# Will this change to a Trainium2 kernel pass its check?

The kernel runs 3 model parts in a row (ditl, santa, persimmon) on the 8 cores of one Trainium2 chip. It is written with Tile and Bass and kept as a source tree under src/, which a build step joins into one file. The check builds it, runs it in the instruction-level simulator with the race detector on, and compares the outputs with a reference. The source before the change passes.

## The change

~~~diff
--- a/src/common/loom.py
+++ b/src/common/loom.py
@@ -1,18 +1,31 @@
-from collections import deque
+from dataclasses import dataclass
 WARM_FROM = 2.0
+@dataclass
+class Entry:
+    scope: str
+    work: object
+    after: tuple
 class Loom:
     def __init__(self, nc, warm):
-        self.nc, self.warm, self.backlog, self.reached, self.clock = nc, warm, deque(), {}, 0.0
+        self.nc, self.warm, self.backlog, self.reached, self.clock = nc, warm, [], {}, 0.0
         self.last_copy = None
-    def later(self, scope, work):
-        self.backlog.append((scope, work))
-    def _piece(self):
-        scope, work = self.backlog[0]
-        with self.nc.named_scope(scope):
-            item = next(work, None)
+    def later(self, scope, work, after=(), low=False):
+        entry = Entry(scope, work, after)
+        at = len(self.backlog) if low else sum(not e.low for e in self.backlog)
+        entry.low = low
+        self.backlog.insert(at, entry)
+    def _due(self, entry):
+        mark, us = entry.after or (None, 0)
+        return mark is None or mark in self.reached and self.clock >= self.reached[mark] + us
+    def _piece(self, force=False):
+        entry = next((e for e in self.backlog if self._due(e)), self.backlog[0] if force and self.backlog else None)
+        if entry is None:
+            return None
+        with self.nc.named_scope(entry.scope):
+            item = next(entry.work, None)
         if item is None:
-            self.backlog.popleft()
-            self.reached[scope] = self.clock
+            self.backlog.remove(entry)
+            self.reached[entry.scope] = self.clock
             return 0.0
         if isinstance(item, str):
             self.reached[item] = self.clock
@@ -20,22 +33,27 @@
         self.clock += item
         return item
     def space(self, us):
-        while us > 0 and self.backlog:
-            us -= self._piece()
+        while us > 0 and (piece := self._piece()) is not None:
+            us -= piece
         return us
     def fill(self, us):
         us = self.space(us)
+        if us > 0:
+            self.clock += us
         if us > WARM_FROM:
             self.warm(us - WARM_FROM / 2)
-            self.clock += us
-    def run(self, work, gap):
+    def spend(self, us):
+        self.clock += us
+    def run(self, work, gap, own=False):
         for item in work:
             if item == 0:
                 self.fill(gap)
+            elif own:
+                self.spend(item)
     def until(self, mark):
         while mark not in self.reached:
             assert self.backlog, f"nothing in the backlog reaches {mark}"
-            self._piece()
+            self._piece(force=True)
     def wait(self, mark, us):
         self.until(mark)
         self.fill(us - (self.clock - self.reached[mark]))
--- a/src/program.py
+++ b/src/program.py
@@ -13,8 +13,8 @@
         self.env, arena = env, env.arena
         self.pool = stack.enter_context(env.tc.tile_pool(name="small", bufs=1))
         banks = {
-            "s1": (0, 1, 2), "s2": (3, 4, 5), "work": (4, 5), "pv": (6,), "wide": (0, 1, 2, 3), "chain": (7,),
-            "late": (4, 5, 6, 7), "values": (6, 7), "early": (5,),
+            "s1": (0, 1, 2), "s2": (3, 4, 5), "work": (4, 5), "pv": (6,), "wide": (0, 1, 2), "chain": (7,),
+            "late": (4, 5, 6, 7), "values": (6, 7), "early": (5,), "own": (6, 3),
         }
         self.roles = {name: Banks(arena, firsts, name) for name, firsts in banks.items()}
         self.scratch = {
--- a/src/santa/run.py
+++ b/src/santa/run.py
@@ -1,3 +1,5 @@
+from itertools import chain
+from src.common.loom import braid
 from src.ditl import mlp as d_mlp
 from src.ditl.config import GROUPS as D_GROUPS
 from src.persimmon import attend as p_attend
@@ -38,23 +40,23 @@
             env.stream.wait_for(arrived)
             s_load.weight(env, "w_up")
             p_load.keys(env)
+            loom.reached["s.loads"] = loom.clock
         loom.later("s.attn", s_attend.attend(env, roles, p.pool, p.scratch["s"], load_rest))
-        for c in range(SEQS // CHUNK):
-            loom.later("p.keys", p_attend.flip_keys(env, roles["work"], c))
-        loom.later("s.up_bias", fold.up_bias(env, roles["work"], p.s_columns))
-    if name == "a":
+        p.flips = chain.from_iterable(p_attend.flip_keys(env, roles["work"], c) for c in range(SEQS // CHUNK))
+        loom.later("s.up_bias", fold.up_bias(env, roles["work"], p.s_columns), after=("s.attn", 0), low=True)
         loom.wait("s.attn.a", 7)
+        loom.later("s.o.b", s_out.project_out(env, roles["own"], p.s["b"]), after=("s.attn.b", 7))
     else:
         loom.until("s.o.b")
+        loom.until("s.up_bias")
 def output(p, name):
     env, loom, banks, g = p.env, p.env.loom, p.roles["chain"], p.s[name]
     if name == "a":
-        loom.run(s_out.project_out(env, banks, g), 0.5)
+        loom.run(s_out.project_out(env, banks, g), 0.5, own=True)
     else:
         loom.later("s.up.a", s_mlp.up(env, p.roles["wide"], p.plain, p.s["a"]))
     s_out.spread(env, banks, p.pool, p.s_columns, g)
     if name == "a":
-        loom.later("s.o.b", s_out.project_out(env, p.roles["work"], p.s["b"]))
         loom.until("s.o.b")
         return
     probe = env.nc.gpsimd.tensor_copy(env.take("s_probe")[:], env["s_h_b"][:1, 0, 0, :1])
@@ -65,7 +67,7 @@
 def up(p, name):
     env, loom, late = p.env, p.env.loom, p.roles["late"]
     if name == "a":
-        loom.later("s.up.b", s_mlp.up(env, p.roles["wide"], p.line, p.s["b"]))
+        loom.later("s.up.b", braid(s_mlp.up(env, p.roles["wide"], p.line, p.s["b"]), p.flips))
         env.fill(1)
         for i in range(2):
             d_mlp.write(env, late, D_GROUPS[i], i)
~~~

## Review

The diff adds an import of braid from src/common/loom.py and a p.flips chain, while its loom.py hunks show no braid. Where do braid, flip_keys, p.keys, s.o.b and the loom calls stand in src/?

~~~text
$ grep -rnE 'braid|flip_keys|p\.keys|p\.flips|s\.o\.b|loom\.|s\.up|s\.loads|up_bias|project_out' src
src/ditl/plan.py:46:    ("d_y_a", (P, 8, 48), BF16, "d.fin.a", "s.up.a", 195168),
src/ditl/plan.py:52:    ("d_y_b", (P, 8, 48), BF16, "d.fin.b", "s.up.a", 65536),
src/ditl/plan.py:61:    ("d_y_c", (P, 8, 32), BF16, "d.fin.b", "s.up.b", 104960),
src/ditl/plan.py:62:    ("d_yrows0", (48, 1024), BF16, "s.up.a", "s.up.b", 102912),
src/ditl/plan.py:63:    ("d_yrows1", (48, 1024), BF16, "s.up.a", "s.up.a", 44544),
src/ditl/plan.py:64:    ("d_every0", (P, 3, 1024), BF16, "s.out.b", "s.up.b", 48768),
src/ditl/plan.py:65:    ("d_every1", (P, 3, 1024), BF16, "s.out.b", "s.up.b", 54912),
src/ditl/run.py:5:from src.common.loom import braid
src/ditl/run.py:69:    env.loom.later("d.attn", d_attend.attend(env, p.roles, pool, p.scratch["d"]))
src/ditl/run.py:75:        loom.wait("d.attn.a", 9)
src/ditl/run.py:77:        loom.until("d.attn.c")
src/ditl/run.py:79:        loom.later("d.up.a", d_mlp.up(env, p.roles["wide"], p.plain, p.d["a"]))
src/ditl/run.py:85:    d_out.project_out(env, work, p.pool, g, load_rest if name == "bc" else lambda name: None)
src/ditl/run.py:87:        up_bias, w_up = p.d_columns.of(env, "ditl_b_up"), env["d_w_up"]
src/ditl/run.py:88:        modulation.bias_through(env, work, env["d_bias"][:, 3:7], lambda k, m: w_up[:, k, m * P : (m + 1) * P], 4, 3, up_bias)()
src/ditl/run.py:91:        env.loom.until("d.up.a")
src/ditl/run.py:96:    loom.later("d.down.a", braid(d_mlp.down(env, wide, p.d["a"]), p.folded, 2))
src/ditl/run.py:97:    loom.later("d.up.b", d_mlp.up(env, wide, p.plain, p.d["b"]))
src/ditl/run.py:98:    loom.later("d.down.b", d_mlp.down(env, wide, p.d["b"]))
src/ditl/run.py:100:        loom.later(f"d.up.{name}", d_mlp.up(env, wide, p.line, p.d[name]))
src/ditl/run.py:101:        loom.later(f"d.down.{name}", d_mlp.down(env, wide, p.d[name]))
src/ditl/out.py:8:def project_out(env, banks, pool, g, arrived=lambda name: None):
src/ditl/out.py:13:        env.loom.run(turn_rows(env, banks, mixed[:, :, at : at + part.own], f"d_mixed_{part.name}", rows, part.own), 0.3)
src/ditl/out.py:15:    arrived(env.loom.last_copy)
src/schedule.py:16:    "d.fin.b", "s.attn.a", "s.out.a", "s.attn.b", "s.out.b", "s.up.a", "s.up.b", "s.down.5", "p.qkv", "p.attn", "p.out", "s.down.2", "end",
src/schedule.py:30:        yield f"d.down.{name}", lambda: loom.wait(f"d.down.{name}", 8)
src/schedule.py:36:        yield f"s.up.{name}", lambda: santa.up(p, name)
src/schedule.py:40:    yield "p.out", lambda: loom.until(f"s.down.{DOWN_ORDER[-1]}")
src/common/loom.py:42:def braid(main, side, every=1):
src/common/env.py:22:        self.loom.fill(us)
src/common/attention.py:125:        env.loom.last_copy = copy(out[:, b : b + 8, :], ps[:]).ins.name
src/santa/mlp.py:13:        ps, bias = banks.next([P, g.cols]), env["s_up_bias"]
src/santa/plan.py:11:    ("s_up_bias", (P, 8), F32, "s.out.a", "s.up.b", 73344),
src/santa/plan.py:14:    ("s_w_up", (P, 16, 1024), BF16, "s.attn.a", "s.up.b", 121344),
src/santa/plan.py:28:    ("s_h_a", (P, 8, 16, 48), BF16, "d.fin.b", "s.up.a", 88576),
src/santa/plan.py:37:    ("s_ht_b", (P, 16, 48), BF16, "s.out.b", "s.up.b", 36864),
src/santa/plan.py:38:    ("s_h_b", (P, 8, 16, 48), BF16, "s.out.a", "s.up.b", 105472),
src/santa/plan.py:39:    ("s_hid_b", (P, 8, 384), BF16, "s.up.b", "p.qkv", 88576),
src/santa/plan.py:44:    ("s_mrow0", (P, 3, 256), BF16, "d.fin.b", "s.up.a", 191840),
src/santa/plan.py:45:    ("s_mrow1", (P, 3, 256), BF16, "d.fin.b", "s.up.a", 193376),
(71 lines in all)
~~~

The grep showed braid at src/common/loom.py:42 and 40 of 71 lines; the places of flip_keys and s.o.b lay beyond them. Following that line and the diff's loom.py hunks, what does braid yield and do, and how do _piece, fill and until work today?

~~~text
$ cat -n src/common/loom.py | sed -n '1,60p'
1	from collections import deque
2	WARM_FROM = 2.0
3	class Loom:
4	    def __init__(self, nc, warm):
5	        self.nc, self.warm, self.backlog, self.reached, self.clock = nc, warm, deque(), {}, 0.0
6	        self.last_copy = None
7	    def later(self, scope, work):
8	        self.backlog.append((scope, work))
9	    def _piece(self):
10	        scope, work = self.backlog[0]
11	        with self.nc.named_scope(scope):
12	            item = next(work, None)
13	        if item is None:
14	            self.backlog.popleft()
15	            self.reached[scope] = self.clock
16	            return 0.0
17	        if isinstance(item, str):
18	            self.reached[item] = self.clock
19	            return 0.0
20	        self.clock += item
21	        return item
22	    def space(self, us):
23	        while us > 0 and self.backlog:
24	            us -= self._piece()
25	        return us
26	    def fill(self, us):
27	        us = self.space(us)
28	        if us > WARM_FROM:
29	            self.warm(us - WARM_FROM / 2)
30	            self.clock += us
31	    def run(self, work, gap):
32	        for item in work:
33	            if item == 0:
34	                self.fill(gap)
35	    def until(self, mark):
36	        while mark not in self.reached:
37	            assert self.backlog, f"nothing in the backlog reaches {mark}"
38	            self._piece()
39	    def wait(self, mark, us):
40	        self.until(mark)
41	        self.fill(us - (self.clock - self.reached[mark]))
42	def braid(main, side, every=1):
43	    for i, item in enumerate(main):
44	        yield item
45	        if i % every == every - 1:
46	            extra = next(side, None)
47	            if extra is not None:
48	                yield extra
49	    yield from side
~~~

The grep also left src/santa/run.py unseen, and the diff edits src/santa/run.py. Following that hunk: in which order do attention, output and up call the loom, and where do they use chain, work and wide banks?

~~~text
$ cat -n src/santa/run.py | sed -n '1,80p'
1	from src.ditl import mlp as d_mlp
2	from src.ditl.config import GROUPS as D_GROUPS
3	from src.persimmon import attend as p_attend
4	from src.persimmon import load as p_load
5	from src.persimmon import out as p_out
6	from src.persimmon import rows as p_rows
7	from src.persimmon.config import CHUNK, SEQS
8	from src.program import EXP_AND_LN
9	from src.santa import attend as s_attend
10	from src.santa import fold, project
11	from src.santa import load as s_load
12	from src.santa import mlp as s_mlp
13	from src.santa import out as s_out
14	from src.santa.config import DOWN_ORDER
15	def enter(p, name):
16	    env, loom, work, pool, s = p.env, p.env.loom, p.roles["chain"], p.pool, p.s[name]
17	    if name == "a":
18	        for tile in ("s_k", "s_v", "s_q", "s_xf"):
19	            env.take(tile)
20	        env.nc.gpsimd.memset(env["s_v"][:, :, 128:129], 1.0)
21	    d_mlp.finish(env, work, pool, p.d[name])
22	    env.fill(0.5)
23	    project.spread(env, work, pool, s)
24	    project.residual(env, p.s_columns, s)
25	    if name == "a":
26	        project.bias_diagonals(env)
27	    project.keys_and_values(env, work, s)
28	    if name == "b":
29	        loom.until("d.down.c")
30	        d_mlp.finish(env, work, pool, p.d["c"])
31	    else:
32	        loom.later("s.q.a", project.queries(env, p.roles["wide"], s))
33	def attention(p, name):
34	    env, loom, roles = p.env, p.env.loom, p.roles
35	    if name == "a":
36	        env.nc.scalar.preload_act_table_set(EXP_AND_LN)
37	        def load_rest(arrived):
38	            env.stream.wait_for(arrived)
39	            s_load.weight(env, "w_up")
40	            p_load.keys(env)
41	        loom.later("s.attn", s_attend.attend(env, roles, p.pool, p.scratch["s"], load_rest))
42	        for c in range(SEQS // CHUNK):
43	            loom.later("p.keys", p_attend.flip_keys(env, roles["work"], c))
44	        loom.later("s.up_bias", fold.up_bias(env, roles["work"], p.s_columns))
45	    if name == "a":
46	        loom.wait("s.attn.a", 7)
47	    else:
48	        loom.until("s.o.b")
49	def output(p, name):
50	    env, loom, banks, g = p.env, p.env.loom, p.roles["chain"], p.s[name]
51	    if name == "a":
52	        loom.run(s_out.project_out(env, banks, g), 0.5)
53	    else:
54	        loom.later("s.up.a", s_mlp.up(env, p.roles["wide"], p.plain, p.s["a"]))
55	    s_out.spread(env, banks, p.pool, p.s_columns, g)
56	    if name == "a":
57	        loom.later("s.o.b", s_out.project_out(env, p.roles["work"], p.s["b"]))
58	        loom.until("s.o.b")
59	        return
60	    probe = env.nc.gpsimd.tensor_copy(env.take("s_probe")[:], env["s_h_b"][:1, 0, 0, :1])
61	    env.stream.wait_for(probe.ins.name)
62	    s_load.weight(env, "w_down")
63	    p_load.weights(env)
64	    p_load.tables(env)
65	def up(p, name):
66	    env, loom, late = p.env, p.env.loom, p.roles["late"]
67	    if name == "a":
68	        loom.later("s.up.b", s_mlp.up(env, p.roles["wide"], p.line, p.s["b"]))
69	        env.fill(1)
70	        for i in range(2):
71	            d_mlp.write(env, late, D_GROUPS[i], i)
72	            loom.space(8)
73	    else:
74	        loom.space(12)
75	        d_mlp.write(env, late, D_GROUPS[2], 2)
76	    loom.until(f"s.up.{name}")
77	    if name == "b":
78	        p_load.output_weights(env)
79	def first_down(p):
80	    env, loom, wide, work = p.env, p.env.loom, p.roles["wide"], p.roles["late"]
~~~

The lines showed braid alternating main and side and draining side last, and run.py lines 42-44 and 68-75: flips on work move beside d_mlp.write on late. Following the diff's flip_keys call, which tiles and banks does flip_keys use, and when does it yield?

~~~text
$ cat -n src/persimmon/attend.py | sed -n '1,60p'
1	from concourse import mybir
2	from src.common.env import ACT, ALU, BF16, F32
3	from src.common.geometry import P
4	from src.common.linear import cost
5	from src.persimmon.config import BLOCKS, CHUNK, FRAME, SCALE, SEQS
6	X = mybir.AxisListType.X
7	def flip_keys(env, banks, c):
8	    nc, rows, half = env.nc, env[f"p_keys{c}"], CHUNK // 2
9	    cols = env.take(f"p_keys{c}")
10	    halves = [banks.next([P, half, BLOCKS, P], BF16) for _ in range(2)]
11	    for b in range(CHUNK):
12	        for block in range(BLOCKS):
13	            nc.tensor.transpose(halves[b // half][:, b % half, block, :], rows[:, b, block, :], env["ident"][:])
14	    nc.vector.tensor_copy(cols[:, :half, :, :], halves[0][:])
15	    nc.scalar.copy(cols[:, half:, :, :], halves[1][:])
16	    yield cost(CHUNK * BLOCKS, P)
17	def pairs_of_q(env, banks):
18	    nc, out, v_cols = env.nc, env["p_q_pairs"], env.take("p_v_cols")
19	    for block in range(BLOCKS):
20	        at = slice(block * P, (block + 1) * P)
21	        ps = banks.next([P, 2, SEQS], BF16)
22	        nc.tensor.transpose(ps[:, 0, :], env["p_qk"][:, 0, at], env["ident"][:SEQS, :SEQS])
23	        nc.tensor.transpose(ps[:, 1, :], env["p_v_rows"][:, at], env["ident"][:SEQS, :SEQS])
24	        for h in range(2):
25	            rows = slice(64 * h, 64 * h + 64)
26	            nc.vector.tensor_copy(out[rows, block, h, :SEQS], ps[rows, 0, :])
27	        nc.vector.tensor_copy(v_cols[:, block, :], ps[:, 1, :])
28	def scores(env, banks, pool):
29	    nc, q, out = env.nc, env["p_q_pairs"], env["p_s_cols"]
30	    ps = banks.next([P, BLOCKS, 2, FRAME])
31	    for b in range(SEQS):
32	        for block in range(BLOCKS):
33	            keys = env[f"p_keys{b // CHUNK}"][:, b % CHUNK, block, :]
34	            nc.tensor.matmul(ps[:, block, :, b], lhsT=keys, rhs=q[:, block, :, b], start=True, stop=True)
35	    env.fill(0.4)
36	    nc.vector.tensor_copy(out[:, :, :, :SEQS], ps[:, :, :, :SEQS])
37	    prod = pool.tile([SEQS, 4, 64], F32, name="p_prod")
38	    qkv = env["p_qk"]
39	    nc.vector.tensor_mul(prod[:].rearrange("f h e -> f (h e)"), qkv[:, 0, :], qkv[:, 1, :])
40	    rows = pool.tile([SEQS, 4], F32, name="p_new_rows")
41	    nc.vector.tensor_reduce(rows[:], prod[:], axis=X, op=ALU.add)
42	    new = env["p_s_new"]
43	    for h in range(2):
44	        nc.vector.tensor_copy(new[64 * h : 64 * h + SEQS, :], rows[:].rearrange("f (c h) -> f h c", h=2)[:, h, :])
45	def softmax(env, banks, pool):
46	    nc, new = env.nc, env["p_s_new"]
47	    w_rows, w_cols = env.take("p_w_rows"), env.take("p_w_cols")
48	    ps = banks.next([P, BLOCKS, P])
49	    for block in range(BLOCKS):
50	        nc.tensor.transpose(ps[:, block, :], env["p_s_cols"][:, block, :, :].rearrange("s h f -> s (h f)"), env["ident_f32"][:])
51	    env.fill(0.6)
52	    top = pool.tile([P, BLOCKS], F32, name="p_top")
53	    nc.vector.tensor_reduce(top[:], ps[:], axis=X, op=ALU.max)
54	    nc.vector.tensor_max(top[:], top[:], new[:])
55	    nc.vector.tensor_scalar(top[:], top[:], -SCALE, None, ALU.mult)
56	    total = pool.tile([P, BLOCKS], F32, name="p_total")
57	    w_new = pool.tile([P, BLOCKS], F32, name="p_w_new")
58	    for block in range(BLOCKS):
59	        bias = top[:, block : block + 1]
60	        nc.scalar.activation(w_rows[:, block, :], ps[:, block, :], ACT.Exp, bias=bias, scale=SCALE, accum_out=total[:, block : block + 1])
~~~

flip_keys takes a second tile named p_keys{c}, asks two banks at line 10 and emits transposes and both copies before its one yield at line 16. From the arena passed in the diff's program.py context, what do next and take do with addresses, stages and tile slots?

~~~text
$ cat -n src/common/arena.py | sed -n '1,80p'
1	from dataclasses import dataclass
2	from concourse import bass, mybir
3	SBUF_BYTES = 200 * 1024
4	BANK_BYTES = 2048
5	BANKS = 8
6	ALIGN = 32
7	@dataclass(frozen=True)
8	class Region:
9	    name: str
10	    shape: tuple
11	    dtype: object
12	    first: str
13	    last: str
14	    at: int
15	    @property
16	    def bytes(self):
17	        n = mybir.dt.size(self.dtype)
18	        for extent in self.shape[1:]:
19	            n *= extent
20	        return -(-n // ALIGN) * ALIGN
21	def check_plan(regions, stages):
22	    when, placed = {s: i for i, s in enumerate(stages)}, []
23	    for r in regions:
24	        lo, hi, end = when[r.first], when[r.last], r.at + r.bytes
25	        assert lo <= hi and end <= SBUF_BYTES, r
26	        for other, a, b, x, y in placed:
27	            assert other != r.name and not (a < end and r.at < b and x <= hi and lo <= y), f"{r.name} meets {other}"
28	        placed.append((r.name, r.at, end, lo, hi))
29	class Arena:
30	    def __init__(self, tc, stack, regions, stages):
31	        self.regions = {r.name: r for r in regions}
32	        check_plan(regions, stages)
33	        self.when, self.now = {s: i for i, s in enumerate(stages)}, 0
34	        self.strays = set()
35	        self.sbuf = stack.enter_context(tc.tile_pool(name="arena", bufs=1))
36	        self.psum = stack.enter_context(tc.tile_pool(name="banks", bufs=1, space=bass.MemoryType.PSUM))
37	    def enter(self, stage):
38	        assert self.when[stage] >= self.now, f"{stage} comes too late"
39	        self.now = self.when[stage]
40	    def check(self, name):
41	        r = self.regions[name]
42	        if not self.when[r.first] <= self.now <= self.when[r.last]:
43	            stage = next(s for s, i in self.when.items() if i == self.now)
44	            self.strays.add(f"{name} lives {r.first}..{r.last}, used in {stage}")
45	    def take(self, name):
46	        self.check(name)
47	        r = self.regions[name]
48	        return self.sbuf.tile(list(r.shape), r.dtype, name=name, offset=r.at)
49	    def bank(self, first, shape, dtype, name):
50	        return self.psum.tile(shape, dtype, name=name, offset=first * BANK_BYTES)
51	class Banks:
52	    def __init__(self, arena, firsts, name):
53	        self.arena, self.firsts, self.name, self.turn = arena, firsts, name, 0
54	    def next(self, shape, dtype=mybir.dt.float32):
55	        first = self.firsts[self.turn % len(self.firsts)]
56	        self.turn += 1
57	        return self.arena.bank(first, shape, dtype, self.name)
58	class Slots:
59	    def __init__(self, arena, names):
60	        self.arena, self.names, self.turn = arena, names, 0
61	    def next(self, shape=None, dtype=None):
62	        r = self.arena.regions[self.names[self.turn % len(self.names)]]
63	        self.arena.check(r.name)
64	        self.turn += 1
65	        return self.arena.sbuf.tile(list(shape or r.shape), dtype or r.dtype, name=r.name, offset=r.at)
~~~

The arena lines showed check_plan refuses repeated names, so the flip is in place, and bank only places a tile at first times BANK_BYTES with no guard between roles. From run.py lines 71 and 75, does d_mlp.write hold a late bank across a fill in which a flip may take 4 or 5?

~~~text
$ cat -n src/ditl/mlp.py | sed -n '1,60p'
1	from src.common import exchange
2	from src.common.env import ACT
3	from src.common.flip import columns_to_rows
4	from src.common.geometry import CORES, OWN, P
5	from src.common.linear import add_blocks, features_by_tokens
6	from src.ditl import modulation
7	from src.ditl.config import K, M, OUT_GROUPS
8	def up(env, banks, line, g):
9	    env.take(f"d_hid_{g.name}")
10	    hid, w = lambda: env[f"d_hid_{g.name}"], lambda: env["d_w_up"]
11	    whole = next(x for x in OUT_GROUPS.values() if g.tiles[0] in x.tiles)
12	    at = OWN * (g.tiles[0] - whole.tiles[0])
13	    h = lambda: env[f"d_h_{whole.name}"]
14	    for m in range(M):
15	        ps, bias = banks.next([P, g.cols]), env["d_bias"]
16	        def evacuate():
17	            return env.nc.scalar.activation(hid()[:, m, :], ps[:], ACT.Gelu_apprx_tanh, bias=bias[:, 3 + m : 4 + m])
18	        pair = lambda k: (w()[:, k, m * P : (m + 1) * P], h()[:, :, k, at : at + g.own])
19	        yield from line.product(ps, K, pair, g.cols, [w(), h()], [hid(), bias], "scalar", evacuate)
20	def down(env, banks, g):
21	    env.take(f"d_part_{g.name}")
22	    weight, act = lambda k, m: env["d_w_down"][:, k, m * P : (m + 1) * P], lambda k: env[f"d_hid_{g.name}"][:, k, :]
23	    def evacuate(m, ps):
24	        copy = env.nc.scalar.copy if m % 2 else env.nc.vector.tensor_copy
25	        copy(env[f"d_part_{g.name}"][:, :, m, :], ps[:].rearrange("p (r t) -> p r t", r=CORES))
26	    yield from features_by_tokens(env, banks, weight, M, range(K), act, g.cols, evacuate)
27	    exchange.scatter_columns(env, f"d_parts_{g.name}", env[f"d_part_{g.name}"][:])
28	def finish(env, banks, pool, g):
29	    n, x, y = g.own, env["d_xf"][:, :, g.mine], env.take(f"d_y_{g.name}")
30	    ps = add_blocks(env, banks, f"d_parts_{g.name}", K * n)
31	    env.fill(0.5)
32	    modulation.add_gated(env, y[:], x, ps[:].rearrange("p (k t) -> p k t", k=K), n, 5)
33	def write(env, banks, g, i):
34	    n, y = len(g.tiles), env[f"d_y_{g.name}"]
35	    rows, every = env.take(f"d_yrows{i % 2}")[: g.own, :], f"d_every{i}"
36	    ps = columns_to_rows(env, banks, lambda c: y[:, c, :], g.own, K)
37	    env.fill(0.5)
38	    env.nc.scalar.copy(rows, ps[:])
39	    exchange.gather(env, every, rows, "R (j i) n -> S (R i) j n", j=n)
40	    out = env.outs[0][g.first : g.first + g.cols, :].rearrange("(j p) n -> p j n", p=P)
41	    env.nc.gpsimd.dma_start(out=out, in_=env[every][:])
~~~

Lines 36-38 hold ps across fill(0.5), and scalar.copy reads it after that fill, while a braided flip puts its own scalar.copy inside it. Following line.product at line 19 and features_by_tokens at 26: how large are the pieces, and how many wide banks stay open together?

~~~text
$ cat -n src/common/linear.py | sed -n '1,80p'
1	from src.common import exchange
2	from src.common.geometry import CORES, P
3	COLUMN = 1 / 1950
4	LEAST = 0.026
5	GRAIN = 0.5
6	def cost(matmuls, columns):
7	    return matmuls * max(LEAST, columns * COLUMN + 0.002)
8	def accumulate(env, ps, pairs):
9	    for _ in accumulating(env, ps, len(pairs), lambda i: pairs[i], 0):
10	        pass
11	def accumulating(env, ps, n, pair, columns):
12	    traced = 0.0
13	    for i in range(n):
14	        lhsT, rhs = pair(i)
15	        env.nc.tensor.matmul(ps, lhsT=lhsT, rhs=rhs, start=i == 0, stop=i == n - 1)
16	        traced += cost(1, columns)
17	        if traced >= GRAIN and i < n - 1:
18	            yield traced
19	            traced = 0.0
20	    yield traced
21	def features_by_tokens(env, banks, weight, k_tiles, m_tiles, act, cols, evacuate):
22	    for m in m_tiles:
23	        ps = banks.next([P, cols])
24	        yield from accumulating(env, ps[:], k_tiles, lambda k: (weight(k, m), act(k)), cols)
25	        evacuate(m, ps)
26	def few_tokens(env, banks, weight, k_tiles, m_tiles, act, n, arrivals=None):
27	    ps = banks.next([P, m_tiles, n])
28	    for m in range(m_tiles):
29	        for k in range(k_tiles):
30	            product = env.nc.tensor.matmul(ps[:, m, :], lhsT=weight(k, m), rhs=act(k), start=k == 0, stop=k == k_tiles - 1)
31	            if arrivals:
32	                exchange.read(env, arrivals, product)
33	    return ps
34	def add_blocks(env, banks, name, n):
35	    ps, recv = banks.next([P, n]), env[name][:].rearrange("p r k t -> p r (k t)")
36	    for r in range(CORES):
37	        product = env.nc.tensor.matmul(ps[:], lhsT=env["ident"][:], rhs=recv[:, r, :], start=r == 0, stop=r == CORES - 1)
38	        exchange.read(env, name, product)
39	    return ps
~~~

features_by_tokens opens one bank at a time (lines 22-25), so three wide banks suffice there; pieces end once they reach 0.5 (lines 5, 17). line.product was not defined there. From the diff's output hunk: what do project_out and spread hold, exchange and fill?

~~~text
$ cat -n src/santa/out.py | sed -n '1,60p'
1	from src.common import exchange
2	from src.common.attention import turn_rows
3	from src.common.geometry import P
4	from src.common.linear import accumulating
5	from src.common.norm import column_norm
6	from src.santa.config import EPS, HEADS, K
7	def project_out(env, banks, g):
8	    mixed = env.take("s_mt")
9	    name = f"s_mixed_{g.name}"
10	    yield from turn_rows(env, banks, mixed, name, env[name][:].rearrange("t r (h e) -> t (r h) e", h=HEADS), g.own)
11	    yield 0.0
12	    rounded = env.take(f"s_xr_{g.name}")
13	    for first in (0, 8):
14	        ps = banks.next([P, 8, g.own])
15	        for m in range(first, first + 8):
16	            pair = lambda k: (env[f"s_w_o{first // 8}"][:, k, (m - first) * P : (m - first + 1) * P], mixed[:, k, :])
17	            yield from accumulating(env, ps[:, m - first, :], K, pair, g.own)
18	        yield 0.0
19	        out = env["s_xf"][:, first : first + 8, g.mine]
20	        env.nc.vector.tensor_add(out, ps[:], out)
21	        env.nc.scalar.copy(rounded[:, first : first + 8, :], out)
22	def spread(env, banks, pool, columns, g):
23	    own, x = env.take(f"s_ht_{g.name}"), env["s_xf"][:, :, g.mine]
24	    column_norm(env, banks, pool, own[:], x, env[f"s_xr_{g.name}"], K, g.own, EPS, True, columns.of(env, "santa_g_m"))
25	    exchange.gather_columns(env, f"s_h_{g.name}", own[:])
26	    env.nc.gpsimd.tensor_add(x, x, columns.of(env, "santa_b_down").unsqueeze(2).to_broadcast([P, K, g.own]))
~~~

project_out takes s_mt (line 8) and reads it over yields at 11 and 18; spread calls column_norm, whose fills those lines did not show. Following late, line.product, CHUNK and SEQS from printed lines: where are their values, definitions and users?

~~~text
$ grep -rnE '(CHUNK|BLOCKS|SEQS|FRAME)[A-Z_, ]* = |"late"|late, |def (product|columns_to_rows|column_norm|gather_columns|turn_rows)|"s_mt"|"p_keys|yield "|yield f"|(plain|line) = |class |\.spread\(env|SEQS, CHUNK' src
src/ditl/run.py:51:    modulation.spread(env, work)
src/ditl/run.py:81:    env, work, g = p.env, p.roles["chain" if name == "a" else "late"], OUT_GROUPS[name]
src/ditl/run.py:89:    d_out.spread(env, work, p.pool, p.d_columns, g)
src/ditl/attend.py:4:from src.common.linear import accumulate, cost, features_by_tokens
src/ditl/modulation.py:21:def product(env, banks):
src/schedule.py:22:    yield "start", lambda: ditl.load_first(p)
src/schedule.py:23:    yield "start", lambda: ditl.first_norm(p)
src/schedule.py:24:    yield "d.mod", lambda: ditl.modulate(p)
src/schedule.py:26:        yield f"d.attn.{name}", lambda: ditl.attention(p, name)
src/schedule.py:27:        yield f"d.out.{name}", lambda: ditl.output(p, group)
src/schedule.py:28:    yield "d.down.a", lambda: ditl.plan_mlp(p)
src/schedule.py:30:        yield f"d.down.{name}", lambda: loom.wait(f"d.down.{name}", 8)
src/schedule.py:31:        yield f"d.fin.{name}", lambda: santa.enter(p, name)
src/schedule.py:33:        yield f"s.attn.{name}", lambda: santa.attention(p, name)
src/schedule.py:34:        yield f"s.out.{name}", lambda: santa.output(p, name)
src/schedule.py:36:        yield f"s.up.{name}", lambda: santa.up(p, name)
src/schedule.py:37:    yield "s.down.5", lambda: santa.first_down(p)
src/schedule.py:38:    yield "p.qkv", lambda: persimmon.rows(p)
src/schedule.py:39:    yield "p.attn", lambda: persimmon.attention(p)
src/schedule.py:40:    yield "p.out", lambda: loom.until(f"s.down.{DOWN_ORDER[-1]}")
src/schedule.py:41:    yield "s.down.2", lambda: santa.last_down(p)
src/common/flip.py:8:def columns_to_rows(env, banks, cols, n, blocks):
src/common/pace.py:12:class Pace:
src/common/norm.py:24:def column_norm(env, banks, pool, out, x, rounded, k_tiles, n, eps, by_table, gain=None):
src/common/line.py:3:class Line:
src/common/line.py:8:    def product(self, ps, n, pair, columns, reads, writes, engine, evacuate):
src/common/line.py:21:class Plain:
src/common/line.py:24:    def product(self, ps, n, pair, columns, reads, writes, engine, evacuate):
src/common/arena.py:8:class Region:
src/common/arena.py:29:class Arena:
src/common/arena.py:51:class Banks:
src/common/arena.py:58:class Slots:
src/common/loom.py:3:class Loom:
src/common/geometry.py:6:class Group:
src/common/stream.py:3:class Stream:
src/common/columns.py:3:class Columns:
src/common/env.py:8:class Env:
src/common/attention.py:10:class Shape:
src/common/attention.py:18:class Unit:
src/common/attention.py:117:def turn_rows(env, banks, out, name, mixed, n):
(78 lines in all)
~~~

The grep put Line.product at src/common/line.py:8 and Plain at 21, and showed late also used for ditl output; CHUNK and SEQS stayed hidden by the cut. s.up.b now braids flips into p.line: does Line hold banks, waits or tile orders over its yields?

~~~text
$ cat -n src/common/line.py | sed -n '1,40p'
1	from src.common.linear import accumulating, cost
2	RING = 4
3	class Line:
4	    def __init__(self, env, name):
5	        self.env, self.name, self.turn = env, name, 0
6	        self.filled = [env.tc.alloc_semaphore(f"{name}_filled{i}") for i in range(RING)]
7	        self.emptied = {e: [env.tc.alloc_semaphore(f"{name}_{e}{i}") for i in range(RING)] for e in ("scalar", "vector")}
8	    def product(self, ps, n, pair, columns, reads, writes, engine, evacuate):
9	        env = self.env
10	        filled, emptied = self.filled[self.turn % RING], self.emptied[engine][self.turn % RING]
11	        self.turn += 1
12	        done = {(filled, 1): [ps[:], *(t[:] for t in reads)], (emptied, 1): [ps[:], *(t[:] for t in writes)]}
13	        with env.tc.tile_critical(name=self.name, done=done) as self.section:
14	            for i in range(n):
15	                lhsT, rhs = pair(i)
16	                last = env.nc.tensor.matmul(ps[:], lhsT=lhsT, rhs=rhs, start=i == 0, stop=i == n - 1)
17	            last.then_inc(filled, 1)
18	            getattr(env.nc, engine).wait_ge(filled, 1)
19	            evacuate().then_inc(emptied, 1)
20	        yield cost(n, columns)
21	class Plain:
22	    def __init__(self, env):
23	        self.env = env
24	    def product(self, ps, n, pair, columns, reads, writes, engine, evacuate):
25	        yield from accumulating(self.env, ps[:], n, pair, columns)
26	        evacuate()
~~~

Line yields once per closed critical section (lines 13-20), so it holds no wide bank over a yield; a main piece there is long and Line reuses RING semaphores. Whether a flip lands inside write depends on fills before it: what fills and banks do spread, column_norm and late's earlier users take?

~~~text
$ grep -rnE 'fill\((0|1|2|3|[4-9]|[a-z])|(banks|work|late)\.next|^[A-Z_, ]*CHUNK[A-Z_, ]* =|^[A-Z_, ]*SEQS[A-Z_, ]* =' src
src/ditl/mlp.py:15:        ps, bias = banks.next([P, g.cols]), env["d_bias"]
src/ditl/mlp.py:31:    env.fill(0.5)
src/ditl/mlp.py:37:    env.fill(0.5)
src/ditl/run.py:70:    env.fill(4)
src/ditl/run.py:78:        env.fill(5)
src/ditl/attend.py:32:        h, w, ps = env["d_h1"], env["d_w_qkv"], ps if j % 4 else banks.next([P, 4, P])
src/ditl/out.py:16:    env.fill(0.4)
src/ditl/out.py:20:        env.fill(1.2 if m + each == K else 0)
src/ditl/modulation.py:18:    ps = banks.next([P, 8], BF16)
src/ditl/modulation.py:22:    silu, acc = env["d_silu"], banks.next([P, 6])
src/ditl/modulation.py:30:    ps = banks.next([6, P])
src/ditl/modulation.py:38:    ps = banks.next([P, 48])
src/ditl/modulation.py:46:    ps = banks.next([P, m_tiles])
src/common/flip.py:4:    ps = banks.next([P, blocks, n], BF16)
src/common/flip.py:9:    ps = banks.next([n, blocks * P], BF16)
src/common/norm.py:20:    ps = banks.next([P, n])
src/common/norm.py:27:    env.fill(0.3)
src/common/norm.py:33:    env.fill(0.12 * k_tiles)
src/common/norm.py:35:    env.fill(0.3)
src/common/warm.py:5:        ps = banks.next([P, P])
src/common/loom.py:26:    def fill(self, us):
src/common/loom.py:34:                self.fill(gap)
src/common/loom.py:41:        self.fill(us - (self.clock - self.reached[mark]))
src/common/columns.py:17:        ps = banks.next([P, self.rows], BF16)
src/common/env.py:21:    def fill(self, us):
src/common/env.py:22:        self.loom.fill(us)
src/common/linear.py:23:        ps = banks.next([P, cols])
src/common/linear.py:27:    ps = banks.next([P, m_tiles, n])
src/common/linear.py:35:    ps, recv = banks.next([P, n]), env[name][:].rearrange("p r k t -> p r (k t)")
src/common/attention.py:39:            masked, ps = cfg.causal and hi == seen, banks.next([P, hi - lo])
src/common/attention.py:55:        ps = banks.next([P, cols])
src/common/attention.py:66:    ps = banks.next([P, len(u.tiles), cfg.width + 1])
src/common/attention.py:120:        ps = banks.next([P, 8, n], BF16)
src/common/attention.py:140:        ps = banks.next([1, n * P])
src/santa/mlp.py:13:        ps, bias = banks.next([P, g.cols]), env["s_up_bias"]
src/santa/mlp.py:23:        ps = banks.next([P, 4, P])
src/santa/mlp.py:36:    env.fill(0.3)
src/santa/mlp.py:43:        env.fill(0.5)
src/santa/project.py:20:    ps = banks.next([g.own, 2, P])
src/santa/project.py:24:    env.fill(0.2)
(70 lines in all)
~~~

column_norm fills 0.3, 0.12 times k_tiles and 0.3 (norm.py:27-35), and flip.py:9 shows columns_to_rows holds one bank, so s.up.a likely outlasts stage a's fills. From space(12) at run.py:74, what CHUNK sizes a flip, and which draws set the turn of late?

~~~text
$ grep -rnE '^[A-Z_0-9, ]*\b(CHUNK|BLOCKS|SEQS|K|M)\b[A-Z_0-9, ]* = |column_norm\(|turn_rows\(|few_tokens\(|bias_through\(|OUT_GROUPS = |OUT_GROUPS: |add_blocks\(|columns_to_rows\(|in range\(0, K, |for part in|each = |for m in range|\("p_keys|f"p_keys' src
src/ditl/first.py:40:    for k in range(0, K, 4):
src/ditl/config.py:4:K = WIDTH // 128
src/ditl/config.py:9:M = HIDDEN // 128
src/ditl/config.py:14:OUT_GROUPS = {"a": GROUPS[0], "bc": Group((3, 4, 5, 6, 7), "bc")}
src/ditl/mlp.py:14:    for m in range(M):
src/ditl/mlp.py:30:    ps = add_blocks(env, banks, f"d_parts_{g.name}", K * n)
src/ditl/mlp.py:36:    ps = columns_to_rows(env, banks, lambda c: y[:, c, :], g.own, K)
src/ditl/run.py:56:    add = modulation.bias_through(env, work, bias[:, 0:3], lambda k, m: w[:, k, m, :], 3, 0, env["d_cols"][:, first : first + 3])
src/ditl/run.py:88:        modulation.bias_through(env, work, env["d_bias"][:, 3:7], lambda k, m: w_up[:, k, m * P : (m + 1) * P], 4, 3, up_bias)()
src/ditl/out.py:11:    for part in (p for p in GROUPS if set(p.tiles) <= set(g.tiles)):
src/ditl/out.py:13:        env.loom.run(turn_rows(env, banks, mixed[:, :, at : at + part.own], f"d_mixed_{part.name}", rows, part.own), 0.3)
src/ditl/out.py:17:    each = K if n * K <= 512 else K // 2
src/ditl/out.py:18:    for m in range(0, K, each):
src/ditl/out.py:19:        ps = few_tokens(env, banks, lambda k, i: w[:, k, (m + i) * P : (m + i + 1) * P], K, each, lambda k: mixed[:, k, :], n)
src/ditl/out.py:25:    column_norm(env, banks, pool, own[:], env["d_xf"][:, :, g.mine], env[f"d_xr_{g.name}"], K, g.own, EPS, True, env["d_gain"][:, K:])
src/ditl/modulation.py:23:    for m in range(6):
src/ditl/modulation.py:44:def bias_through(env, banks, out, weight, m_tiles, s, biases):
src/ditl/modulation.py:47:    for m in range(m_tiles):
src/common/flip.py:8:def columns_to_rows(env, banks, cols, n, blocks):
src/common/norm.py:24:def column_norm(env, banks, pool, out, x, rounded, k_tiles, n, eps, by_table, gain=None):
src/common/linear.py:26:def few_tokens(env, banks, weight, k_tiles, m_tiles, act, n, arrivals=None):
src/common/linear.py:28:    for m in range(m_tiles):
src/common/linear.py:34:def add_blocks(env, banks, name, n):
src/common/attention.py:117:def turn_rows(env, banks, out, name, mixed, n):
src/santa/config.py:4:K = WIDTH // 128
src/santa/config.py:10:M = HIDDEN // 128
src/santa/mlp.py:12:    for m in range(M):
src/santa/mlp.py:22:    for m in range(0, K, 4):
src/santa/mlp.py:35:    ps = add_blocks(env, banks, f"s_parts_{j}", K * OWN)
src/santa/mlp.py:42:        ps = columns_to_rows(env, banks, lambda c: y[:, 8 * half + c, :], own, 8)
src/santa/project.py:9:    column_norm(env, banks, pool, own[:], y[:], y, HALF, g.own, EPS, False)
src/santa/project.py:39:    for m in range(2):
src/santa/fold.py:9:    for m in range(m_tiles):
src/santa/out.py:10:    yield from turn_rows(env, banks, mixed, name, env[name][:].rearrange("t r (h e) -> t (r h) e", h=HEADS), g.own)
src/santa/out.py:15:        for m in range(first, first + 8):
src/santa/out.py:24:    column_norm(env, banks, pool, own[:], x, env[f"s_xr_{g.name}"], K, g.own, EPS, True, columns.of(env, "santa_g_m"))
src/persimmon/config.py:2:K = WIDTH // 128
src/persimmon/config.py:3:SEQS = 48
src/persimmon/config.py:5:BLOCKS = 2
src/persimmon/config.py:11:CHUNK = 6
(55 lines in all)
~~~

The last lines gave CHUNK 6, BLOCKS 2, SEQS 48; the third write likely gets bank 4. Open: Line's semaphore handling in the library, s.o.b starting inside the first project_out, and Tile's exact rule for an overlapped live bank. What does the check report?

## Verdict

1. The flips leave the backlog before s.up_bias and are braided into s.up.b, so they now run beside d_mlp.write.
2. d_mlp.write draws a late bank, fills 0.5, then emits scalar.copy from it (ditl/mlp.py:36-38). arena.bank only places a tile; roles share banks 4 and 5.
3. From norm.py's fills and run.py:69-72, s.up.a likely lasts past stage a's fills, so s.up.b starts fresh at space(12). A Line piece costs 16*(384/1950+0.002)=3.183, taking K as 16 from s_w_up; a flip costs 12*(128/1950+0.002)=0.812. Three of each give 11.983, below 12, so a fourth main piece runs. The next piece is a flip, inside write's fill.
4. The third write likely gets bank 4. The flip takes 4 and 5.
5. The flip's transposes then need bank 4 released by write's scalar.copy, which stands behind the flip's own scalar.copy, which needs those transposes: a cycle. Tile's release rule was not read; a bad read is the alternative.
6. features_by_tokens opens one bank at a time, so three wide banks suffice there. Line's semaphore reuse with three banks is open. s_mt shared by s.o.b and the first project_out is open.

Forecast: deadlock.

## The check

~~~text
tile_stack_ditl_santa_persimmon.py: 45 modules, 1991 lines
E   concourse.bass_interp.DeadlockException: Deadlock detected!
E   Tile work_4016 (needed by I-4023, InstMatmult from src/persimmon/attend.py:13) is waiting for a slot of tag 'offset=8192 bytes=2048 bufs=1 align_bytes=32' of pool 'banks' (bufs=1); all of that tag's slots are held by late_4004.
E   Tile p_keys3_4014 (needed by I-4029, InstTensorCopy from src/persimmon/attend.py:14) is waiting for a slot of tag 'offset=185696 bytes=3072 bufs=1 align_bytes=32' of pool 'arena' (bufs=1); all of that tag's slots are held by p_keys3_2538.
E   If the tiles on a line above must be live at the same time, raise bufs= for their tag or give some of them another tag.
E   If tiles on the same bytes must be live at the same time, give one of them other bytes, for example with offset= or a larger ring window.
Core 0 deadlocked waiting for tile slot work_4016 (space=PSUM, bytes=262144, tag=Some("offset=8192 bytes=2048 bufs=1 align_bytes=32_banks_98")) in I-4023
Core 0 deadlocked waiting for tile slot p_keys3_4014 (space=SB, bytes=393216, tag=Some("offset=185696 bytes=3072 bufs=1 align_bytes=32_arena_95")) in I-4029
(cores stuck: [0]; every core's waits and its program are in check.log)
1 failed
~~~

## Finding the cause

The check showed a build deadlock: work_4016 waits for bank 4 (offset 8192) held by late_4004, and p_keys3_4014 waits behind the transposes. Which other places draw from work, late, values, early, own, chain or wide, so that a free pair of banks can be chosen?

~~~text
$ grep -rnE 'roles(\[|, |\.|$)|roles =|"(late|values|early|own|chain|work|wide)"' src
src/ditl/run.py:20:    env, work = p.env, p.roles["work"]
src/ditl/run.py:34:    env, work, wide, pool = p.env, p.roles["work"], p.roles["wide"], p.pool
src/ditl/run.py:37:    p.columns_of_x, p.own_x = d_first.columns(env, wide, pool), d_first.own_columns(env, (p.roles["pv"], p.roles["chain"]))
src/ditl/run.py:49:    env, work, wide, pool, columns = p.env, p.roles["work"], p.roles["wide"], p.pool, p.d_columns
src/ditl/run.py:69:    env.loom.later("d.attn", d_attend.attend(env, p.roles, pool, p.scratch["d"]))
src/ditl/run.py:79:        loom.later("d.up.a", d_mlp.up(env, p.roles["wide"], p.plain, p.d["a"]))
src/ditl/run.py:81:    env, work, g = p.env, p.roles["chain" if name == "a" else "late"], OUT_GROUPS[name]
src/ditl/run.py:93:    env, loom, wide, work, s_cols = p.env, p.env.loom, p.roles["wide"], p.roles["work"], p.s_columns
src/ditl/attend.py:38:def _unit(env, roles, scratch, g, h, rows, shift):
src/ditl/attend.py:53:def attend(env, roles, pool, scratch):
src/ditl/attend.py:54:    shift, units = attention.row_shift(env, roles["s2"]), []
src/ditl/attend.py:57:        units += [_unit(env, roles, scratch, g, h, rows, shift) for h in range(HEADS)]
src/ditl/attend.py:58:    fillers = [(("shift", 0), queries_or_keys(env, roles["early"], GROUPS[1], 0, False)), (("third", 0), values(env, roles["values"]))]
src/ditl/attend.py:59:    return attention.pipeline(env, ATTENTION, roles, pool, scratch["w"], units, fillers)
src/schedule.py:44:    env.loom = Loom(env.nc, warmer(env, program.roles["pv"]))
src/common/attention.py:76:def pipeline(env, cfg, roles, pool, slots, units, fillers):
src/common/attention.py:85:        "first": lambda u: maxima(env, cfg, roles["s1"], pool, u), "shift": lambda u: _shift(env, slots, u),
src/common/attention.py:86:        "third": lambda u: blend(env, cfg, roles["pv"], pool, u.w, u), "second": lambda u: weights(env, cfg, roles["s2"], u.w, u),
src/santa/run.py:18:    env, loom, work, pool, s = p.env, p.env.loom, p.roles["chain"], p.pool, p.s[name]
src/santa/run.py:34:        loom.later("s.q.a", project.queries(env, p.roles["wide"], s))
src/santa/run.py:36:    env, loom, roles = p.env, p.env.loom, p.roles
src/santa/run.py:44:        loom.later("s.attn", s_attend.attend(env, roles, p.pool, p.scratch["s"], load_rest))
src/santa/run.py:45:        p.flips = chain.from_iterable(p_attend.flip_keys(env, roles["work"], c) for c in range(SEQS // CHUNK))
src/santa/run.py:46:        loom.later("s.up_bias", fold.up_bias(env, roles["work"], p.s_columns), after=("s.attn", 0), low=True)
src/santa/run.py:48:        loom.later("s.o.b", s_out.project_out(env, roles["own"], p.s["b"]), after=("s.attn.b", 7))
src/santa/run.py:53:    env, loom, banks, g = p.env, p.env.loom, p.roles["chain"], p.s[name]
src/santa/run.py:57:        loom.later("s.up.a", s_mlp.up(env, p.roles["wide"], p.plain, p.s["a"]))
src/santa/run.py:68:    env, loom, late = p.env, p.env.loom, p.roles["late"]
src/santa/run.py:70:        loom.later("s.up.b", braid(s_mlp.up(env, p.roles["wide"], p.line, p.s["b"]), p.flips))
src/santa/run.py:82:    env, loom, wide, work = p.env, p.env.loom, p.roles["wide"], p.roles["late"]
src/santa/run.py:91:    env, work = p.env, p.roles["late"]
src/santa/run.py:101:    p_out.project_out(p.env, p.roles["late"])
src/santa/attend.py:25:def attend(env, roles, pool, scratch, then):
src/santa/attend.py:27:    place_keys(env, roles["work"], a)
src/santa/attend.py:28:    shift = attention.diagonal_shift(env, roles["work"], scratch["diag"])
src/santa/attend.py:30:    fillers = [(("first", HEADS), _later_keys(env, roles["work"], roles["chain"], b, then))]
src/santa/attend.py:31:    yield from attention.pipeline(env, ATTENTION, roles, pool, scratch["w"], units, fillers)
src/persimmon/run.py:7:    env, work = p.env, p.roles["late"]
src/persimmon/run.py:21:    env, work, pool = p.env, p.roles["late"], p.pool
src/program.py:16:            "s1": (0, 1, 2), "s2": (3, 4, 5), "work": (4, 5), "pv": (6,), "wide": (0, 1, 2), "chain": (7,),
(42 lines in all)
~~~

The list showed values used by ditl attention, while late is drawn later at santa/run.py:82, 91, 101 and persimmon/run.py:7, 21, and the warmer draws pv. If writes move off late, its turn shifts: where do the later stages in santa/run.py draw late and another role?

~~~text
$ cat -n src/santa/run.py | sed -n '64,110p'
64	    s_load.weight(env, "w_down")
65	    p_load.weights(env)
66	    p_load.tables(env)
67	def up(p, name):
68	    env, loom, late = p.env, p.env.loom, p.roles["late"]
69	    if name == "a":
70	        loom.later("s.up.b", braid(s_mlp.up(env, p.roles["wide"], p.line, p.s["b"]), p.flips))
71	        env.fill(1)
72	        for i in range(2):
73	            d_mlp.write(env, late, D_GROUPS[i], i)
74	            loom.space(8)
75	    else:
76	        loom.space(12)
77	        d_mlp.write(env, late, D_GROUPS[2], 2)
78	    loom.until(f"s.up.{name}")
79	    if name == "b":
80	        p_load.output_weights(env)
81	def first_down(p):
82	    env, loom, wide, work = p.env, p.env.loom, p.roles["wide"], p.roles["late"]
83	    env.take("s_y")
84	    for j in DOWN_ORDER:
85	        loom.later(f"s.down.{j}", s_mlp.down(env, wide, j))
86	    loom.wait("s.down.5", 7)
87	    s_mlp.finish(env, work, p.unfinished.pop(0))
88	    p_rows.gather_x(env)
89	    env.fill(6.5)
90	def collect(p, last=False, write=False):
91	    env, work = p.env, p.roles["late"]
92	    traced = [j for j in p.unfinished if f"s.down.{j}" in env.loom.reached]
93	    for j in traced if last else traced[:-1]:
94	        s_mlp.finish(env, work, j)
95	        p.unfinished.remove(j)
96	    while write and p.writes and not set(p.writes[0][0]) & set(p.unfinished):
97	        _, first, n = p.writes.pop(0)
98	        s_mlp.write(env, work, 2 - len(p.writes), first, n)
99	def last_down(p):
100	    collect(p)
101	    p_out.project_out(p.env, p.roles["late"])
102	    collect(p, write=True)
103	    collect(p, last=True, write=True)
~~~

The roles are needed in full to see which bank pairs are disjoint from work on 4 and 5 and from wide on 0 to 2. Following the diff's program.py hunk, which banks does each role hold?

~~~text
$ cat -n src/program.py | sed -n '1,40p'
1	from src.common.arena import Banks, Slots
2	from src.common.columns import Columns
3	from src.common.line import Line, Plain
4	from src.ditl.config import COLUMNS as D_COLUMNS
5	from src.ditl.config import GROUPS as D_GROUPS
6	from src.persimmon.config import COLUMNS as P_COLUMNS
7	from src.santa.config import COLUMNS as S_COLUMNS
8	from src.santa.config import DOWN_ORDER
9	from src.santa.config import GROUPS as S_GROUPS
10	EXP_AND_LN = "natural_log_exp_and_others"
11	class Program:
12	    def __init__(self, env, stack):
13	        self.env, arena = env, env.arena
14	        self.pool = stack.enter_context(env.tc.tile_pool(name="small", bufs=1))
15	        banks = {
16	            "s1": (0, 1, 2), "s2": (3, 4, 5), "work": (4, 5), "pv": (6,), "wide": (0, 1, 2), "chain": (7,),
17	            "late": (4, 5, 6, 7), "values": (6, 7), "early": (5,), "own": (6, 3),
18	        }
19	        self.roles = {name: Banks(arena, firsts, name) for name, firsts in banks.items()}
20	        self.scratch = {
21	            tag: {
22	                "w": Slots(arena, weights), "diag": Slots(arena, (f"{tag}_diag0", f"{tag}_diag1")),
23	                "mrow": Slots(arena, (f"{tag}_mrow0", f"{tag}_mrow1")),
24	            }
25	            for tag, weights in (("d", ("d_w0", "d_w1", "d_w2")), ("s", ("s_w0", "s_w1")))
26	        }
27	        self.d_columns, self.s_columns, self.p_columns = (
28	            Columns(table, f"{tag}_rows", f"{tag}_cols") for table, tag in ((D_COLUMNS, "d"), (S_COLUMNS, "s"), (P_COLUMNS, "p"))
29	        )
30	        self.line, self.plain = Line(env, "line"), Plain(env)
31	        self.d, self.s = {g.name: g for g in D_GROUPS}, {g.name: g for g in S_GROUPS}
32	        self.unfinished, self.writes = list(DOWN_ORDER), [((3, 4, 5), 3, 3), ((0, 1), 0, 2), ((2,), 2, 1)]
~~~

The printed message named late_4004 as the holder, so it matters which other waits the scheduler printed. Following the message's names, what do the check.log lines say on late_4004, work_4016 and p_keys3_4014?

~~~text
$ grep -rnE 'late_4004|work_4016|p_keys3_4014|p_keys3_2538' check.log
20838:Core 0 deadlocked waiting for tile slot work_4016 (space=PSUM, bytes=262144, tag=Some("offset=8192 bytes=2048 bufs=1 align_bytes=32_banks_98")) in instruction I-4023
20839:Core 0 deadlocked waiting for tile slot p_keys3_4014 (space=SB, bytes=393216, tag=Some("offset=185696 bytes=3072 bufs=1 align_bytes=32_arena_95")) in instruction I-4029
21061:I-2541:  SP DMACopy out=[sym_ap(p_keys3_2538)] in=[sym_ap(persimmon_k_past)] queue=qSPDynamicHW mode=Copy oob_is_err=True cce_op=AluOpType.bypass single_packet=False ant_dge_precooked=True  update:S[load8]+=16 layer=timed_kernel/s.attn.a/s.attn
21281:E   Tile work_4016 (needed by I-4023, InstMatmult from src/persimmon/attend.py:13) is waiting for a slot of tag 'offset=8192 bytes=2048 bufs=1 align_bytes=32' of pool 'banks' (bufs=1); all of that tag's slots are held by late_4004.
21282:E   Tile p_keys3_4014 (needed by I-4029, InstTensorCopy from src/persimmon/attend.py:14) is waiting for a slot of tag 'offset=185696 bytes=3072 bufs=1 align_bytes=32' of pool 'arena' (bufs=1); all of that tag's slots are held by p_keys3_2538.
~~~

check.log:20838-20839 showed I-4023 waiting for the slot of work_4016 and I-4029 for that of p_keys3_4014; lines 21281-21282 named the holders, late_4004 and p_keys3_2538. program.py:17 showed values on banks 6 and 7, disjoint from work and wide. Does moving the three writes to values clear the cycle?

work_4016 waits for the slot at offset 8192, which is bank 4 (4 times 2048), held by late_4004. In santa/run.py:76-77 space(12) ends after a main piece of s.up.b, then d_mlp.write draws bank 4 from late and calls fill(0.5) at ditl/mlp.py:37. The diff's braid makes the next piece a flip, and flip_keys draws banks 4 and 5 from work. Its transposes need bank 4 released, which needs write's scalar.copy at mlp.py:38; that copy is emitted behind the flip's scalar.copy, which waits for the transposes. p_keys3_4014 waits because those transposes still have to read p_keys3_2538. The braid in santa/run.py:70 set it off.

~~~diff
--- a/src/santa/run.py
+++ b/src/santa/run.py
@@ -65,16 +65,16 @@
     p_load.weights(env)
     p_load.tables(env)
 def up(p, name):
-    env, loom, late = p.env, p.env.loom, p.roles["late"]
+    env, loom, values = p.env, p.env.loom, p.roles["values"]
     if name == "a":
         loom.later("s.up.b", braid(s_mlp.up(env, p.roles["wide"], p.line, p.s["b"]), p.flips))
         env.fill(1)
         for i in range(2):
-            d_mlp.write(env, late, D_GROUPS[i], i)
+            d_mlp.write(env, values, D_GROUPS[i], i)
             loom.space(8)
     else:
         loom.space(12)
-        d_mlp.write(env, late, D_GROUPS[2], 2)
+        d_mlp.write(env, values, D_GROUPS[2], 2)
     loom.until(f"s.up.{name}")
     if name == "b":
         p_load.output_weights(env)
~~~

The build likely gets past this cycle, since writes then hold bank 6 or 7 while flips use 4 and 5 and s.up.b uses 0 to 2. The check likely passes; the remaining doubt is Line's semaphore reuse with three wide banks, which was not read in the library.

~~~text
tile_stack_ditl_santa_persimmon.py: 45 modules, 1991 lines
Relative error of output 0 in the simulator: 2.257e-03
Relative error of output 1 in the simulator: 4.509e-03
Relative error of output 2 in the simulator: 5.110e-03
1 passed
~~~

The fix was run again with one part left out at a time (lines of the changed kernel):
- src/santa/run.py:68: needed; without it: E   NameError: name 'values' is not defined
- src/santa/run.py:73: needed; without it: E   NameError: name 'late' is not defined
- src/santa/run.py:77: needed; without it: E   NameError: name 'late' is not defined

## Why

The diff braids the flips into s.up.b, so a flip can be emitted inside the fill(0.5) at src/ditl/mlp.py:37, while d_mlp.write still holds its bank for the scalar.copy at line 38. In the failing build, work_4016 waited at I-4023, a transpose of flip_keys, for the slot at offset 8192, bank 4, held by late_4004. The flip's own scalar.copy is emitted before that of the write and needs the blocked transposes. With all three writes moved to values, on banks 6 and 7, the check passed. The runs leaving out one edit ended in NameError, so they do not isolate which write needed the move.

In these runs, a flip drawing the bank that a write held over its fill deadlocked the build, while flips emitted before the writes, or on banks apart from theirs, passed.

Read before the verdict: src/common/loom.py:1-60, src/santa/run.py:1-80, src/persimmon/attend.py:1-60, src/common/arena.py:1-80, src/ditl/mlp.py:1-60, src/common/linear.py:1-80, src/santa/out.py:1-60, src/common/line.py:1-40.
